# Will this change to a Trainium2 kernel pass its check?

The kernel runs 3 model parts in a row (nomic, lumina, bloom560) on the 8 cores of one Trainium2 chip. It is written with Tile and Bass and kept as a source tree under src/, which a build step joins into one file. The check builds it, runs it in the instruction-level simulator with the race detector on, and compares the outputs with a reference. The source before the change passes.

## The change

~~~diff
--- a/src/common/attention.py
+++ b/src/common/attention.py
@@ -78,8 +78,9 @@
         self.turned = self.free["low", i % 2] = pipe.mark("tensor", last)
     def copy_rows(self, i, b):
         nc, pipe = self.nc, self.pipe
-        pipe.wait("scalar", self.turned)
-        made = pipe.mark("scalar", nc.scalar.copy(b.q[64:65, b.q0 : b.q0 + b.w], self.mix[i % 2][64:65, : b.w]))
+        engine, copy = ("vector", nc.vector.tensor_copy) if self.single else ("scalar", nc.scalar.copy)
+        pipe.wait(engine, self.turned)
+        made = pipe.mark(engine, copy(b.q[64:65, b.q0 : b.q0 + b.w], self.mix[i % 2][64:65, : b.w]))
         self.ready[i] = self.free["mix", i % 2] = made
     def next_st(self):
         slot = self.n_st % 2
@@ -123,7 +124,7 @@
             self.nc.tensor.matmul(self.mix[1][:], self.consts.ident, self.consts.low[:].rearrange("p m n -> p (m n)"), start=True, stop=True)
     def run(self, blocks):
         tiles, self.waiting = self.nk // P, []
-        turn_at = lambda i: tiles // 2 if i else tiles - 3
+        turn_at = lambda i: tiles - 4 if i else tiles - 3
         plan = []
         for i in range(1, len(blocks)):
             units, last = self.score_units(i, blocks[i]), turn_at(i - 1) - 3
@@ -146,6 +147,8 @@
                 self.end(i - 1, blocks[i - 1], (0, 2, 3).index(t))
             if t == turn_at(i) + 1 and i + 1 < len(blocks):
                 self.copy_rows(i + 1, blocks[i + 1])
+            if t in (1, 3):
+                take(g)
             if g + 2 < len(steps):
                 self.scores_t(*steps[g + 2])
             add()
--- a/src/lumina/ahead.py
+++ b/src/lumina/ahead.py
@@ -5,7 +5,7 @@
         self.own_mod, self.fold, self.vecs = own_mod, fold, vecs
         self.tables = tables.Tables(nc, arena, consts, nat, vecs)
     def hooks(self):
-        return {0: self._begin, 8: self._modulate, **self.tables.hooks(9), 17: self._columns, **self.fold.hooks(18)}
+        return {0: self._begin, **self.tables.hooks(4), 11: self._modulate, 17: self._columns, **self.fold.hooks(18)}
     def _begin(self):
         self.own_mod.multiply((0, 1))
         self.own_mod.load()
--- a/src/lumina/qkv.py
+++ b/src/lumina/qkv.py
@@ -3,7 +3,7 @@
 from src.lumina.config import BLOCK, COLS, HALF_CHUNKS, HEADS, TOKENS
 from src.lumina.fold import V
 TILES = ((2, "qk"), (1, "k"), (0, "q"))
-UNITS_BEHIND = {5: 1, 6: 1, 7: 1, 8: 1}
+UNITS_BEHIND = {5: 1, 6: 1, 7: 2}
 class Heads:
     def __init__(self, nc, arena, consts, x, fold, tables):
         self.nc, self.consts, self.x = nc, consts, x
@@ -85,6 +85,8 @@
         self.pv = att.mix[1][:, : 2 * COLS].rearrange("p (t n) -> p t n", t=2)
         att.n_score = 1
         for s in range(n + 3):
+            if 0 <= s - 3 < n:
+                self.place(s - 3)
             if 0 <= s - 1 < n:
                 self.norm(s - 1)
             if s < n:
@@ -93,13 +95,13 @@
                 self.rotate(s - 2)
             if 2 <= s < 2 + TOKENS // P // 2:
                 self.values(2 * (s - 2))
-            if 0 <= s - 3 < n:
-                self.place(s - 3)
-            if 0 <= s - 1 < n:
+            if s == n - 1:
                 self.apply(s - 1)
             att.free["score", 0], att.free["score", 1] = self.at("ln", n - 1), self.at("normed", n - 2)
             for _ in range(UNITS_BEHIND.get(s, 0)):
                 maxima.pop(0)()
+            if 0 <= s - 1 < n and s != n - 1:
+                self.apply(s - 1)
         for i in range(2):
             att.free["st", i] = self.marks["home1", n - 2 + i]
             att.free["prob", i], att.free["inv", i] = self.marks["turned", n - 1], self.marks["normed", n - 1]
--- a/src/nomic/attend.py
+++ b/src/nomic/attend.py
@@ -2,7 +2,6 @@
 from src.common.attention import Attention, Block, halves
 from src.common.kinds import ALU, BF, P
 from src.nomic.config import BLOCK, KEY_CHUNK, MAIN, QUERY_BLOCKS, REST, SCALE, SHARED_BLOCKS, TOKENS
-VALUES_BEHIND = (1, 3, 5)
 def _own_store(send, q0, w):
     n = REST if q0 < 256 else MAIN
     if q0 < 256:
@@ -32,10 +31,11 @@
     pipe.begin()
     with tc.tile_critical(name="n_att", done=pipe.done):
         att.begin()
-        for n, unit in enumerate(att.score_units(0, blocks[0])):
+        values = heads.values(att)
+        for unit in att.score_units(0, blocks[0]):
             unit()
-            if n in VALUES_BEHIND:
-                heads.values(att, VALUES_BEHIND.index(n))
+            next(values)
+        list(values)
         att.run(blocks)
         pipe.close(att.tiles() + [(v, ("tensor", "scalar")), (consts.mask, ("vector",)), *[(x, ("tensor", "vector", "scalar")) for x in q],
                                   *[(x, ("tensor", "vector")) for x in [*k, *twins[0], *twins[1]]],
--- a/src/nomic/qkv.py
+++ b/src/nomic/qkv.py
@@ -36,7 +36,7 @@
         span = slice(n0, n0 + w)
         homes = [x[0:64, span] for x in self.k] if which else [self.q[0][0:64, span], self.both[64:128, span]]
         for h, home in enumerate(homes):
-            (nc.scalar.copy if u % 2 else nc.vector.tensor_copy)(home, ps[64 * h : 64 * h + 64])
+            (nc.vector.tensor_copy if u in (2, 4) else nc.scalar.copy)(home, ps[64 * h : 64 * h + 64])
     def shared_half(self):
         nc, high = self.nc, slice(64, 128)
         for at, lo, hi, n in ((128, 256, 768, 512), (0, 0, 128, 128)):
@@ -44,16 +44,21 @@
             for i, first in enumerate((lo, hi)):
                 nc.tensor.matmul(ps[:], self.pick[high, i, high], self.both[high, first : first + n], start=i == 0, stop=i == 1)
             nc.scalar.copy(self.q[1][0:64, at : at + n], ps[:])
-    def values(self, att, g):
-        nc, pipe, t0, slot = self.nc, att.pipe, 4 * g, g % 2
-        n, ps = min(4, TILES - t0), att.mix[slot][:].rearrange("p (t n) -> p t n", n=P)
-        pipe.wait("tensor", att.free.get(("mix", slot)))
-        for t in range(n):
-            tok = slice((t0 + t) * P, (t0 + t + 1) * P)
-            last = project.accumulate(nc, ps[:, t, :], ((self.xt[:, c, tok], self.sel[2][:, c, :]) for c in range(CHUNKS)))
-        pipe.wait("scalar", pipe.mark("tensor", last))
-        nc.scalar.copy(self.v[:, t0 : t0 + n, 0, 0:64], ps[:, :n, 0:64])
-        att.free["mix", slot] = pipe.mark("scalar", nc.scalar.copy(self.v[:, t0 : t0 + n, 1, 64:128], ps[:, :n, 64:128]))
+    def values(self, att):
+        nc, pipe = self.nc, att.pipe
+        for t0 in range(0, TILES, 4):
+            slot, n = t0 // 4 % 2, min(4, TILES - t0)
+            ps = att.mix[slot][:].rearrange("p (t n) -> p t n", n=P)
+            pipe.wait("tensor", att.free.get(("mix", slot)))
+            for t in range(n):
+                tok = slice((t0 + t) * P, (t0 + t + 1) * P)
+                last = project.accumulate(nc, ps[:, t, :], ((self.xt[:, c, tok], self.sel[2][:, c, :]) for c in range(CHUNKS)))
+                if t < n - 1:
+                    yield
+            pipe.wait("scalar", pipe.mark("tensor", last))
+            nc.scalar.copy(self.v[:, t0 : t0 + n, 0, 0:64], ps[:, :n, 0:64])
+            att.free["mix", slot] = pipe.mark("scalar", nc.scalar.copy(self.v[:, t0 : t0 + n, 1, 64:128], ps[:, :n, 64:128]))
+            yield
     def run(self, tiles, raw, tables):
         nc = self.nc
         project.keep_warm(nc, self.arena, self.consts, "turn", 16, 1)
@@ -66,11 +71,14 @@
             for i in range(2):
                 nc.vector.tensor_scalar(self.pick[:, i, :], self.consts.ident, self.consts.mask[:, i : i + 1], None, ALU.mult)
         units = [(which, n) for which in (0, 1) for n in range(len(SPANS))]
+        project.keep_warm(nc, self.arena, self.consts, "turn", 20, 1)
         select(0)
         base.widen(0)
         self.project(*units[0])
         self.project(*units[1])
         select(1)
+        select(2)
+        pick()
         self.cos = base.turn(0, "tab")
         base.widen(1)
         self.project(*units[2])
@@ -84,9 +92,6 @@
                 self.project(*units[u + 4])
             if u:
                 self.place(u - 1, *units[u - 1])
-            if u == 1:
-                pick()
             if u == 3:
                 self.shared_half()
-                select(2)
 
~~~

## Review

The diff moves place before norm, and apply behind the maxima units except at s == n - 1, in the step loop of src/lumina/qkv.py. What do the step methods of Heads read, write and wait on, and which marks do they leave?

~~~text
$ cat -n src/lumina/qkv.py | sed -n '1,80p'
1	from src.common import project
2	from src.common.kinds import ACT, ALU, BF, P
3	from src.lumina.config import BLOCK, COLS, HALF_CHUNKS, HEADS, TOKENS
4	from src.lumina.fold import V
5	TILES = ((2, "qk"), (1, "k"), (0, "q"))
6	UNITS_BEHIND = {5: 1, 6: 1, 7: 1, 8: 1}
7	class Heads:
8	    def __init__(self, nc, arena, consts, x, fold, tables):
9	        self.nc, self.consts, self.x = nc, consts, x
10	        self.tables, self.mats, self.turns = tables.base.tables, tables.mats, tables.tile
11	        self.wf, self.bias, self.bv = fold.out, fold.bias, fold.bv
12	        self.v = arena.tile("l_v", [P, TOKENS // P, HEADS, 128], BF)
13	        for h in range(HEADS):
14	            nc.gpsimd.memset(self.v[:, :, h, 0:64] if h == 1 else self.v[:, :, h, 64:128], 1.0)
15	        self.q, self.k = ([arena.tile(f"l_{key}{h}", [P, TOKENS], BF) for h in range(HEADS)] for key in "qk")
16	        for tile in self.q + self.k:
17	            nc.gpsimd.memset(tile[64:128, :], 0.0)
18	        for tile in self.k:
19	            nc.gpsimd.memset(tile[64:65, :], 1.0)
20	        self.eps = arena.eps[1e-6]
21	        self.homes = {"k": self.k[0:2], "q": self.q[0:2], "qk": (self.q[2], self.k[2])}
22	        self.units = [(at, gain, b) for at, gain in TILES for b in range(2)]
23	        self.marks = {}
24	    def at(self, what, u):
25	        return self.marks.get((what, u))
26	    def project(self, u):
27	        at, _, b = self.units[u]
28	        self.pipe.wait("tensor", self.at("normed", u - 3))
29	        out = self.ps[u % 3].rearrange("p (r n) -> p r n", n=BLOCK)
30	        for c in range(HALF_CHUNKS):
31	            last = self.nc.tensor.matmul(out, self.wf[:, c, 128 * at : 128 * at + 128], self.x[:, 4 * b : 4 * b + 4, c, :],
32	                                         start=c == 0, stop=c == HALF_CHUNKS - 1)
33	        self.pipe.wait("scalar", self.pipe.mark("tensor", last), self.at("ms", u - 2))
34	        one = self.nc.scalar.activation(self.sq[u % 2], self.ps[u % 3], ACT.Square, bias=self.bias[:, at : at + 1])
35	        self.marks["sq", u] = self.pipe.mark("scalar", one)
36	    def values(self, t0):
37	        nc, pipe, v = self.nc, self.pipe, self.v
38	        pipe.wait("tensor", self.at("v", t0 - 2))
39	        for t in range(2):
40	            pairs = [(self.x[:, t0 + t, c, :], self.wf[:, c, V]) for c in range(HALF_CHUNKS)]
41	            last = project.accumulate(nc, self.pv[:, t, :], pairs + [(self.consts.ones_b[0:1, :], self.bv[0:1, :])])
42	        pipe.wait("scalar", pipe.mark("tensor", last))
43	        parts = self.pv.rearrange("p t (h e) -> p t h e", e=64)
44	        nc.scalar.copy(v[:, t0 : t0 + 2, 0:3:2, 0:64], parts[:, :, 0:3:2, :])
45	        self.marks["v", t0] = pipe.mark("scalar", nc.scalar.copy(v[:, t0 : t0 + 2, 1, 64:128], parts[:, :, 1, :]))
46	    def norm(self, u):
47	        nc, pipe, i = self.nc, self.pipe, u % 2
48	        pipe.wait("tensor", self.marks["sq", u], self.at("ln", u - 2))
49	        self.marks["ms", u] = pipe.mark("tensor", nc.tensor.matmul(self.ms[i], self.consts.head_mean, self.sq[i], start=True, stop=True))
50	        pipe.wait("scalar", self.marks["ms", u], self.at("normed", u - 2))
51	        self.marks["ln", u] = pipe.mark("scalar", nc.scalar.activation(self.rms[i], self.ms[i], ACT.Ln, bias=self.eps))
52	        pipe.wait("scalar", self.marks["ln", u])
53	        self.marks["rms", u] = pipe.mark("scalar", nc.scalar.activation(self.rms[i], self.rms[i], ACT.Exp, scale=-0.5))
54	    def apply(self, u):
55	        nc, pipe, i = self.nc, self.pipe, u % 2
56	        pipe.wait("vector", self.marks["rms", u])
57	        at = self.units[u][0]
58	        one = nc.vector.scalar_tensor_tensor(self.nrm[i], self.ps[u % 3], self.bias[:, at : at + 1], self.rms[i], ALU.add, ALU.mult)
59	        self.marks["normed", u] = pipe.mark("vector", one)
60	    def rotate(self, u):
61	        nc, pipe, i = self.nc, self.pipe, u % 2
62	        _, gain, b = self.units[u]
63	        span = slice(512 * b, 512 * b + 512)
64	        pipe.wait("vector", self.marks["normed", u], self.at("turned", u - 2))
65	        for to, table in zip((self.a[i], self.b[i]), self.tables):
66	            one = nc.vector.tensor_tensor(to, self.nrm[i], table[:, span], ALU.mult)
67	        pipe.wait("tensor", pipe.mark("vector", one), self.at("home0", u - 2), self.at("home1", u - 2))
68	        nc.tensor.matmul(self.turn[i], self.mats[gain][0], self.a[i], start=True, stop=False)
69	        one = nc.tensor.matmul(self.turn[i], self.mats[gain][1], self.b[i], start=False, stop=True)
70	        self.marks["turned", u] = pipe.mark("tensor", one)
71	    def place(self, u):
72	        nc, pipe, i = self.nc, self.pipe, u % 2
73	        _, gain, b = self.units[u]
74	        span = slice(512 * b, 512 * b + 512)
75	        for h, (engine, copy) in enumerate((("scalar", nc.scalar.copy), ("vector", nc.vector.tensor_copy))):
76	            pipe.wait(engine, self.marks["turned", u])
77	            one = copy(self.homes[gain][h][0:64, span], self.turn[i][64 * h : 64 * h + 64])
78	            self.marks[f"home{h}", u] = pipe.mark(engine, one)
79	    def run(self, att, maxima):
80	        n, self.pipe = len(self.units), att.pipe
~~~

Unit u uses ps[u % 3], and place, rotate and norm link through marks; apply(5) writes normed 5 on vector. The step loop also overwrites att.free for both score slots after each step. How do the attention units in src/common/attention.py take and release those slots, and which waits guard copy_rows?

~~~text
$ cat -n src/common/attention.py | sed -n '22,101p'
22	        self.probs = [arena.tile(f"{tag}_prob{i}", [P, nk // P, 512], BF) for i in range(1 if prob1 else 2)]
23	        self.prob = [[tile[:, t, :] for t in range(nk // P)] for tile in self.probs] + ([prob1] if prob1 else [])
24	        self.inv = [arena.tile(f"{tag}_inv{i}", [P, 512], F32) for i in range(2)]
25	        self.single = nk == chunk
26	        self.neg = None if self.single else arena.tile(tag + "_neg", [P, 2, nk // chunk, 4], F32)
27	        self.low = arena.tile(tag + "_low", [P, 2, 4], BF)
28	        self.maxima, self.ready, self.twinned = {}, {}, {}
29	        self.twins_free = None
30	        self.free = {}
31	        self.n_score = self.n_st = 0
32	        self.stored = {}
33	    def tiles(self):
34	        all3 = ("tensor", "vector", "scalar")
35	        out = [(t, ("tensor", "vector")) for t in self.score] + [(t, ("tensor", "vector", "scalar")) for t in self.probs]
36	        out += [(t, all3) for t in self.st]
37	        out += [(t, all3) for t in self.mix] + [(t, ("vector", "scalar")) for t in self.inv]
38	        out += [] if self.single else [(self.neg, ("vector",))]
39	        return out + [(self.low, ("tensor", "vector")), (self.consts.low, ("tensor",))]
40	    def score_units(self, i, b):
41	        def unit(t, c):
42	            slot = self.n_score % 2
43	            self.n_score += 1
44	            ps = self.score[slot]
45	            self.pipe.wait("tensor", self.free.get(("score", slot)))
46	            rows, half = slice(b.q0 + t * P, b.q0 + (t + 1) * P), self.chunk // 2
47	            both = ps[:].rearrange("p (h n) -> p h n", h=2)[:, :, :half]
48	            split = i > 0
49	            if split:
50	                self.pipe.wait("tensor", self.twinned[id(b.twin)])
51	            for h in range(2):
52	                part, k0 = slice(64 * h, 64 * h + 64) if split else slice(0, P), c * self.chunk + h * half
53	                q, k = (b.twin[0], b.twin[1][part, c * half : (c + 1) * half]) if split and h else (b.q, b.k[part, k0 : k0 + half])
54	                last = self.nc.tensor.matmul(both[:, h], q[part, rows], k, start=True, stop=True)
55	            self.pipe.wait("vector", self.pipe.mark("tensor", last), self.free.get(("low", i % 2)) if self.single else None)
56	            out = self.low[:, i % 2, t : t + 1] if self.single else self.neg[:, i % 2, c, t : t + 1]
57	            best = self.nc.vector.reduce_max(out, both, AX.XY, negate=True)
58	            self.free["score", slot] = self.maxima[i] = self.pipe.mark("vector", best)
59	        return [lambda t=t, c=c: unit(t, c) for c in range(self.nk // self.chunk) for t in range(b.w // P)]
60	    def make_twin(self, b):
61	        half = self.chunk // 2
62	        q, k = (x[64:128, :] for x in b.twin)
63	        src = b.k[0:64, :].rearrange("p (c h n) -> p c h n", h=2, n=half)[:, :, 1]
64	        self.pipe.wait("vector", self.twins_free)
65	        self.nc.vector.tensor_copy(q, b.q[0:64, :])
66	        last = self.nc.vector.tensor_copy(k.rearrange("p (c n) -> p c n", n=half), src)
67	        self.twinned[id(b.twin)] = self.pipe.mark("vector", last)
68	    def rows(self, i, b):
69	        nc, pipe, n, ps = self.nc, self.pipe, b.w // P, self.mix[i % 2]
70	        low, made = self.low[:, i % 2, :n], self.maxima[i]
71	        if not self.single:
72	            neg = self.neg[:, i % 2]
73	            pipe.wait("vector", made, self.free.get(("low", i % 2)))
74	            made = pipe.mark("vector", nc.vector.tensor_tensor(low, neg[:, 0, :n], neg[:, 1, :n], ALU.min))
75	        pipe.wait("tensor", made, self.free.get(("mix", i % 2)))
76	        for t in range(n):
77	            last = nc.tensor.matmul(ps[64:65, t * P : (t + 1) * P], low[:, t : t + 1], self.consts.ident, start=True, stop=True)
78	        self.turned = self.free["low", i % 2] = pipe.mark("tensor", last)
79	    def copy_rows(self, i, b):
80	        nc, pipe = self.nc, self.pipe
81	        pipe.wait("scalar", self.turned)
82	        made = pipe.mark("scalar", nc.scalar.copy(b.q[64:65, b.q0 : b.q0 + b.w], self.mix[i % 2][64:65, : b.w]))
83	        self.ready[i] = self.free["mix", i % 2] = made
84	    def next_st(self):
85	        slot = self.n_st % 2
86	        self.n_st += 1
87	        self.pipe.wait("tensor", self.free.get(("st", slot)))
88	        return slot, self.st[slot]
89	    def scores_t(self, i, b, t):
90	        slot, ps = self.next_st()
91	        self.pipe.wait("tensor", self.ready[i])
92	        one = self.nc.tensor.matmul(ps[:, : b.w], b.k[:, t * P : (t + 1) * P], b.q[:, b.q0 : b.q0 + b.w], start=True, stop=True)
93	        self.waiting.append((slot, self.pipe.mark("tensor", one)))
94	    def step(self, i, b, t, tiles):
95	        nc, pipe, (slot, done) = self.nc, self.pipe, self.waiting.pop(0)
96	        mix, prob = self.mix[i % 2], self.prob[i % 2]
97	        pipe.wait("scalar", done, self.free.get(("prob", i % 2)) if t == 0 else None)
98	        made = pipe.mark("scalar", nc.scalar.activation(prob[t][:, : b.w], self.st[slot][:, : b.w], ACT.Exp, scale=self.scale))
99	        self.free["st", slot] = made
100	        def add():
101	            pipe.wait("tensor", made, self.free.get(("mix", i % 2)) if t == 0 else None)
~~~

The loop of run in src/common/attention.py gained a take at t 1 and 3 and a new turn_at. How are plan, take, turn and copy_rows sequenced there, and which deadlines does the plan honour?

~~~text
$ cat -n src/common/attention.py | sed -n '102,175p'
102	            last = nc.tensor.matmul(mix[:, : b.w], b.v(t), prob[t][:, : b.w], start=t == 0, stop=t == tiles - 1)
103	            if t == tiles - 1:
104	                self.free["prob", i % 2] = pipe.mark("tensor", last)
105	        return add
106	    def end(self, i, b, part):
107	        nc, pipe, (good, sums) = self.nc, self.pipe, halves(b.top)
108	        mix, inv = self.mix[i % 2], self.inv[i % 2]
109	        if part == 0:
110	            pipe.wait("scalar", self.free["prob", i % 2], self.free.get(("inv", i % 2)))
111	            self.inverted = pipe.mark("scalar", nc.scalar.activation(inv[good, : b.w], mix[sums, : b.w], ACT.Ln))
112	        elif part == 1:
113	            pipe.wait("scalar", self.inverted)
114	            self.inverted = pipe.mark("scalar", nc.scalar.activation(inv[good, : b.w], inv[good, : b.w], ACT.Exp, scale=-1.0))
115	        else:
116	            pipe.wait("vector", self.inverted)
117	            last = pipe.mark("vector", b.store(nc.vector, mix[good, : b.w], inv[good, : b.w]))
118	            self.free["mix", i % 2] = self.free["inv", i % 2] = last
119	            self.stored[id(b.home)] = (b.home, last)
120	    def begin(self, warm=0):
121	        self.nc.scalar.preload_act_table_set(EXP_SET)
122	        for _ in range(warm):
123	            self.nc.tensor.matmul(self.mix[1][:], self.consts.ident, self.consts.low[:].rearrange("p m n -> p (m n)"), start=True, stop=True)
124	    def run(self, blocks):
125	        tiles, self.waiting = self.nk // P, []
126	        turn_at = lambda i: tiles // 2 if i else tiles - 3
127	        plan = []
128	        for i in range(1, len(blocks)):
129	            units, last = self.score_units(i, blocks[i]), turn_at(i - 1) - 3
130	            first = tiles if i > 1 else last + 2
131	            plan += [(tiles * (i - 1) + last - (len(units) - 1 - n) * first // len(units), unit) for n, unit in enumerate(units)]
132	            if all(b.twin is not blocks[i].twin for b in blocks[1:i]):
133	                plan.insert(max(0, len(plan) - len(units) - 2), (plan[max(0, len(plan) - len(units) - 2)][0], lambda b=blocks[i]: self.make_twin(b)))
134	        def take(g):
135	            while plan and plan[0][0] <= g:
136	                plan.pop(0)[1]()
137	        self.rows(0, blocks[0])
138	        self.copy_rows(0, blocks[0])
139	        steps = [(i, b, t) for i, b in enumerate(blocks) for t in range(tiles)]
140	        for step in steps[:2]:
141	            self.scores_t(*step)
142	        take(-1)
143	        for g, (i, b, t) in enumerate(steps):
144	            add = self.step(i, b, t, tiles)
145	            if i and t in (0, 2, 3):
146	                self.end(i - 1, blocks[i - 1], (0, 2, 3).index(t))
147	            if t == turn_at(i) + 1 and i + 1 < len(blocks):
148	                self.copy_rows(i + 1, blocks[i + 1])
149	            if g + 2 < len(steps):
150	                self.scores_t(*steps[g + 2])
151	            add()
152	            take(g)
153	            if t == turn_at(i) and i + 1 < len(blocks):
154	                self.rows(i + 1, blocks[i + 1])
155	        for part in range(3):
156	            self.end(i, b, part)
157	def bufs(make, tag, nk, chunk, first, last, probs=2):
158	    out = [make(f"{tag}_prob{i}", nk // P * 1024, first, last) for i in range(probs)]
159	    out += [make(f"{tag}_inv{i}", 2048, first, last) for i in range(2)]
160	    out += [] if nk == chunk else [make(tag + "_neg", 8 * (nk // chunk) * 4, first, last)]
161	    return out + [make(tag + "_low", 16, first, last)]
~~~

Slots of score are waited through att.free, which a unit sets to its own reduce_max mark; in run, copy_rows comes before the next scores_t, and a unit with i above 0 reads twins. Which PSUM tiles does the step loop of Heads in src/lumina/qkv.py share with those slots, and in what order did it issue norm, project, apply, place and maxima?

~~~text
$ cat -n src/lumina/qkv.py | sed -n '79,125p'
79	    def run(self, att, maxima):
80	        n, self.pipe = len(self.units), att.pipe
81	        self.sq, self.nrm, self.a, self.b = (att.prob[0][2 * i : 2 * i + 2] for i in range(4))
82	        self.rms = [tile[:] for tile in att.inv]
83	        self.ms, self.turn = [att.score[0][:, 512 * i : 512 * i + 512] for i in range(2)], [t[:] for t in att.st]
84	        self.ps = [att.score[1][:, 0:512], att.score[1][:, 512:1024], att.mix[0][:]]
85	        self.pv = att.mix[1][:, : 2 * COLS].rearrange("p (t n) -> p t n", t=2)
86	        att.n_score = 1
87	        for s in range(n + 3):
88	            if 0 <= s - 1 < n:
89	                self.norm(s - 1)
90	            if s < n:
91	                self.project(s)
92	            if 0 <= s - 2 < n:
93	                self.rotate(s - 2)
94	            if 2 <= s < 2 + TOKENS // P // 2:
95	                self.values(2 * (s - 2))
96	            if 0 <= s - 3 < n:
97	                self.place(s - 3)
98	            if 0 <= s - 1 < n:
99	                self.apply(s - 1)
100	            att.free["score", 0], att.free["score", 1] = self.at("ln", n - 1), self.at("normed", n - 2)
101	            for _ in range(UNITS_BEHIND.get(s, 0)):
102	                maxima.pop(0)()
103	        for i in range(2):
104	            att.free["st", i] = self.marks["home1", n - 2 + i]
105	            att.free["prob", i], att.free["inv", i] = self.marks["turned", n - 1], self.marks["normed", n - 1]
106	        att.twins_free = self.marks["home0", n - 1]
107	        att.free["mix", 0], att.free["mix", 1] = self.marks["normed", n - 1], self.marks["v", TOKENS // P - 2]
108	    def tiles(self):
109	        return (
110	            [(t, ("tensor", "vector", "scalar")) for t in [*self.q, *self.k, self.x, self.wf]]
111	            + [(t, ("vector",)) for t in self.tables] + [(t, ("tensor",)) for t in (self.turns, self.bv, self.consts.ones_b)]
112	            + [(self.v, ("tensor", "scalar")), (self.bias, ("scalar", "vector")), (self.consts.eps, ("scalar",))]
113	        )
~~~

The printed loop is the one before the change. Copying rows moves from scalar to vector when single is true, so who calls close, and where are wait and mark of the pipe and twins_free of Attention defined?

~~~text
$ grep -rnE 'close\(|def wait|def mark|twins_free|class Pipe|copy_rows|single|chunk=|score_units|Attention\(' src
src/schedule.py:149:        def wait():
src/common/norm.py:15:    def close(self, eps, load=True):
src/common/norm.py:25:    return stats.close(eps, load)
src/common/pipe.py:2:class Pipe:
src/common/pipe.py:11:    def mark(self, engine, inst):
src/common/pipe.py:15:    def wait(self, engine, *marks):
src/common/pipe.py:20:    def close(self, tiles, early=()):
src/common/attention.py:25:        self.single = nk == chunk
src/common/attention.py:26:        self.neg = None if self.single else arena.tile(tag + "_neg", [P, 2, nk // chunk, 4], F32)
src/common/attention.py:29:        self.twins_free = None
src/common/attention.py:38:        out += [] if self.single else [(self.neg, ("vector",))]
src/common/attention.py:40:    def score_units(self, i, b):
src/common/attention.py:55:            self.pipe.wait("vector", self.pipe.mark("tensor", last), self.free.get(("low", i % 2)) if self.single else None)
src/common/attention.py:56:            out = self.low[:, i % 2, t : t + 1] if self.single else self.neg[:, i % 2, c, t : t + 1]
src/common/attention.py:64:        self.pipe.wait("vector", self.twins_free)
src/common/attention.py:71:        if not self.single:
src/common/attention.py:79:    def copy_rows(self, i, b):
src/common/attention.py:129:            units, last = self.score_units(i, blocks[i]), turn_at(i - 1) - 3
src/common/attention.py:138:        self.copy_rows(0, blocks[0])
src/common/attention.py:148:                self.copy_rows(i + 1, blocks[i + 1])
src/nomic/mix.py:26:        self.moments = self.stats.close(EPS, load)
src/nomic/attend.py:27:    att = Attention(arena, pipe, consts, "n", TOKENS, KEY_CHUNK, SCALE)
src/nomic/attend.py:35:        for n, unit in enumerate(att.score_units(0, blocks[0])):
src/nomic/attend.py:40:        pipe.close(att.tiles() + [(v, ("tensor", "scalar")), (consts.mask, ("vector",)), *[(x, ("tensor", "vector", "scalar")) for x in q],
src/lumina/mix.py:17:    def close(self, g):
src/lumina/mix.py:26:        ps = total.close(g)
src/lumina/mix.py:32:    mean, rstd = stats.close(EPS)
src/lumina/attend.py:15:    att = Attention(arena, pipe, consts, "l", TOKENS, TOKENS, SCALE, [flat[:, 512 * t : 512 * t + 512] for t in range(TOKENS // P)])
src/lumina/attend.py:26:        maxima = att.score_units(0, blocks[0])
src/lumina/attend.py:32:        pipe.close(att.tiles() + heads.tiles() + [(kt, ("tensor", "vector"))], att.stored.values())
src/lumina/qkv.py:106:        att.twins_free = self.marks["home0", n - 1]
~~~

The units at s 5, 6 and 7 find slots guarded by normed 4, ln 5 and the vector work of rotate(5). Open: att.free for st at line 104 names home1 (vector) alone, though home0 is a scalar copy of the same turn tile; the scalar copy_rows stood between. What do wait and mark in Pipe, found by the grep, really emit?

~~~text
$ cat -n src/common/pipe.py | sed -n '1,40p'
1	ENGINES = ("tensor", "vector", "scalar")
2	class Pipe:
3	    def __init__(self, tc, name):
4	        self.nc = tc.nc
5	        self.sems = {e: tc.alloc_semaphore(f"{name}_{e}") for e in ENGINES}
6	        self.begin()
7	    def begin(self):
8	        self.count = dict.fromkeys(ENGINES, 0)
9	        self.seen = {e: dict.fromkeys(ENGINES, 0) for e in ENGINES}
10	        self.done = {}
11	    def mark(self, engine, inst):
12	        inst.then_inc(self.sems[engine], 1)
13	        self.count[engine] += 1
14	        return engine, self.count[engine]
15	    def wait(self, engine, *marks):
16	        for mark in marks:
17	            if mark is not None and self.seen[engine][mark[0]] < mark[1]:
18	                getattr(self.nc, engine).wait_ge(self.sems[mark[0]], mark[1])
19	                self.seen[engine][mark[0]] = mark[1]
20	    def close(self, tiles, early=()):
21	        for engine in ENGINES:
22	            mine = [tile[:] for tile, engines in tiles if engine in engines]
23	            if self.count[engine]:
24	                self.done[(self.sems[engine], self.count[engine])] = mine
25	        for tile, (engine, count) in early:
26	            self.done.setdefault((self.sems[engine], count), []).append(tile[:])
~~~

The same grep pointed to src/lumina/attend.py for the Attention of this model, its maxima and its close. What runs between the last step of Heads.run and att.run, and is there another tensor wait on scalar?

~~~text
$ cat -n src/lumina/attend.py | sed -n '1,45p'
1	from src.common import exchange
2	from src.common.attention import Attention, Block, halves
3	from src.common.kinds import ALU, BF, P
4	from src.lumina.config import BLOCK, HEADS, QUERY_BLOCKS, SCALE, TOKENS
5	WARM = 14
6	def _store(send, top, q0, w):
7	    good, _ = halves(top)
8	    out = send[good, q0 // BLOCK : (q0 + w) // BLOCK, :]
9	    cut = lambda x: x.rearrange("p (s n) -> p s n", n=BLOCK)
10	    return lambda vector, mix, inv: vector.tensor_tensor(out, cut(mix), cut(inv), ALU.mult)
11	def attend(nc, tc, arena, pipe, consts, heads):
12	    q, k, v = heads.q, heads.k, heads.v
13	    send = [arena.tile(f"l_send{h}", [P if h == 1 else 64, 8, BLOCK], BF) for h in range(HEADS)]
14	    flat = heads.x[:].rearrange("p r c n -> p (r c n)")
15	    att = Attention(arena, pipe, consts, "l", TOKENS, TOKENS, SCALE, [flat[:, 512 * t : 512 * t + 512] for t in range(TOKENS // P)])
16	    kt = arena.tile("l_kt", [P, HEADS, TOKENS // 2], BF)
17	    wf = heads.wf[:].rearrange("p c n -> p (c n)")
18	    twins = [(wf[:, h * TOKENS : (h + 1) * TOKENS], kt[:, h, :]) for h in range(HEADS)]
19	    blocks = [
20	        Block(q[h], k[h], lambda t, h=h: v[:, t, h, :], q0, w, h != 1, _store(send[h], h != 1, q0, w), send[h], twins[h])
21	        for h in (2, 0, 1) for q0, w in QUERY_BLOCKS[h]
22	    ]
23	    pipe.begin()
24	    with tc.tile_critical(name="l_att", done=pipe.done):
25	        att.begin(WARM)
26	        maxima = att.score_units(0, blocks[0])
27	        with nc.named_scope("l_qkv"):
28	            heads.run(att, maxima)
29	        for unit in maxima:
30	            unit()
31	        att.run(blocks)
32	        pipe.close(att.tiles() + heads.tiles() + [(kt, ("tensor", "vector"))], att.stored.values())
33	    recv = [arena.tile(f"l_recv{i}", [P if i == 0 else 64, 8, BLOCK], BF) for i in range(2)]
34	    groups = [[(recv[1][:], send[2][:])], [(recv[0][0:64], send[0][:]), (recv[0][64:128], send[1][64:128])]]
35	    return recv, exchange.all_to_all(tc, groups, "R p S n -> S p R n")
~~~

The new values generator is in the diff. Which twins and tiles does the other model use?

~~~text
$ cat -n src/nomic/attend.py | sed -n '1,50p'
1	from src.common import exchange
2	from src.common.attention import Attention, Block, halves
3	from src.common.kinds import ALU, BF, P
4	from src.nomic.config import BLOCK, KEY_CHUNK, MAIN, QUERY_BLOCKS, REST, SCALE, SHARED_BLOCKS, TOKENS
5	VALUES_BEHIND = (1, 3, 5)
6	def _own_store(send, q0, w):
7	    n = REST if q0 < 256 else MAIN
8	    if q0 < 256:
9	        out = send[:, q0 // REST : (q0 + w) // REST, MAIN:BLOCK]
10	    else:
11	        out = send[:, (q0 - 256) // MAIN : (q0 - 256 + w) // MAIN, 0:MAIN]
12	    cut = lambda x: x.rearrange("p (s n) -> p s n", n=n)
13	    return lambda vector, mix, inv: vector.tensor_tensor(out, cut(mix), cut(inv), ALU.mult)
14	def _shared_store(send, q0, mask):
15	    n, cols = (REST, slice(MAIN, BLOCK)) if q0 == 0 else (MAIN, slice(0, MAIN))
16	    good, _ = halves(False)
17	    cut = lambda x: x.rearrange("p (s n) -> p s n", n=n)
18	    def store(vector, mix, inv):
19	        for half in range(2):
20	            out, keep = send[good, 4 * half : 4 * half + 4, cols], mask[good, half : half + 1]
21	            last = vector.scalar_tensor_tensor(out, cut(mix), keep, cut(inv), ALU.mult, ALU.mult)
22	        return last
23	    return store
24	def attend(nc, tc, arena, pipe, consts, heads):
25	    q, k, v = heads.q, heads.k, heads.v
26	    send = [arena.tile("n_send0", [64, 8, BLOCK], BF), arena.tile("n_send1", [P, 8, BLOCK], BF)]
27	    att = Attention(arena, pipe, consts, "n", TOKENS, KEY_CHUNK, SCALE)
28	    twins = [(arena.tile(f"n_q{h}t", q[h].shape, BF), arena.tile(f"n_k{h}t", [P, TOKENS // 2], BF)) for h in range(2)]
29	    blocks = [Block(q[0], k[0], lambda t: v[:, t, 0, :], q0, w, True, _own_store(send[0], q0, w), send[0], twins[0]) for q0, w in QUERY_BLOCKS]
30	    blocks += [Block(q[1], k[1], lambda t: v[:, t, 1, :], q0, w, False, _shared_store(send[1], q0, consts.mask), send[1], twins[1])
31	               for q0, w in SHARED_BLOCKS]
32	    pipe.begin()
33	    with tc.tile_critical(name="n_att", done=pipe.done):
34	        att.begin()
35	        for n, unit in enumerate(att.score_units(0, blocks[0])):
36	            unit()
37	            if n in VALUES_BEHIND:
38	                heads.values(att, VALUES_BEHIND.index(n))
39	        att.run(blocks)
40	        pipe.close(att.tiles() + [(v, ("tensor", "scalar")), (consts.mask, ("vector",)), *[(x, ("tensor", "vector", "scalar")) for x in q],
41	                                  *[(x, ("tensor", "vector")) for x in [*k, *twins[0], *twins[1]]],
42	                                  *[(x, ("tensor",)) for x in [heads.xt, heads.sel[2]]]], att.stored.values())
43	    recv = arena.tile("n_recv", [P, 8, BLOCK], BF)
44	    exchange.all_to_all(tc, [[(recv[0:64], send[0][:]), (recv[64:128], send[1][64:128])]], "R p S n -> S p R n")
45	    return recv
~~~

The diff moves select(2) and pick earlier in src/nomic/qkv.py, adds a keep_warm and changes the engines of the copies in place. Which tiles do select and pick write?

~~~text
$ cat -n src/nomic/qkv.py | sed -n '1,80p'
1	from src.common import project, rope
2	from src.common.kinds import ALU, BF, P
3	from src.nomic import inputs
4	from src.nomic.config import CHUNKS, HALF, TILES, TOKENS
5	SPANS = ((0, 512), (512, 512), (1024, 256))
6	class Heads:
7	    def __init__(self, nc, arena, consts):
8	        self.nc, self.arena, self.consts = nc, arena, consts
9	        self.xt = arena.tile("n_xt", [P, CHUNKS, TOKENS], BF)
10	        self.sel = [arena.tile(f"n_ws{k}", [P, CHUNKS, 128], BF) for k in "qkv"]
11	        self.k = [arena.tile(f"n_k{i}", [P, TOKENS], BF) for i in range(2)]
12	        self.q = [arena.tile("n_q0", [P, TOKENS], BF), arena.tile("n_q1", [P, HALF], BF)]
13	        self.both = arena.tile("n_qall", [P, TOKENS], BF)
14	        for tile in self.q + self.k:
15	            nc.gpsimd.memset(tile[64:128, :], 0.0)
16	        for tile in self.k:
17	            nc.gpsimd.memset(tile[64:65, :], 1.0)
18	        self.v = arena.tile("n_v", [P, TILES, 2, 128], BF)
19	        nc.gpsimd.memset(self.v[:, :, 0, 64:128], 1.0)
20	        nc.gpsimd.memset(self.v[:, :, 1, 0:64], 1.0)
21	        self.pick = arena.tile("n_pick", [P, 2, P], BF)
22	        self.raw, self.rotated = {}, {}
23	    def project(self, which, n):
24	        nc, (n0, w) = self.nc, SPANS[n]
25	        ps = self.arena.bank("qk", [P, w])
26	        project.accumulate(nc, ps[:], ((self.sel[which][:, c, :], self.xt[:, c, n0 : n0 + w]) for c in range(CHUNKS)))
27	        self.raw[which, n] = self.arena.tile("n_raw", [P, 512], BF, bufs=4)
28	        nc.scalar.copy(self.raw[which, n][:, :w], ps[:])
29	    def rotate(self, which, n):
30	        nc, (n0, w) = self.nc, SPANS[n]
31	        span = slice(n0, n0 + w)
32	        raw = self.raw[which, n][:, :w]
33	        ps = self.rotated[which, n] = rope.turn(nc, self.arena, self.consts, "n", raw, self.cos[:, span], self.sin[:, span], w)
34	    def place(self, u, which, n):
35	        nc, (n0, w), ps = self.nc, SPANS[n], self.rotated[which, n]
36	        span = slice(n0, n0 + w)
37	        homes = [x[0:64, span] for x in self.k] if which else [self.q[0][0:64, span], self.both[64:128, span]]
38	        for h, home in enumerate(homes):
39	            (nc.scalar.copy if u % 2 else nc.vector.tensor_copy)(home, ps[64 * h : 64 * h + 64])
40	    def shared_half(self):
41	        nc, high = self.nc, slice(64, 128)
42	        for at, lo, hi, n in ((128, 256, 768, 512), (0, 0, 128, 128)):
43	            ps = self.arena.bank("qk", [64, n])
44	            for i, first in enumerate((lo, hi)):
45	                nc.tensor.matmul(ps[:], self.pick[high, i, high], self.both[high, first : first + n], start=i == 0, stop=i == 1)
46	            nc.scalar.copy(self.q[1][0:64, at : at + n], ps[:])
47	    def values(self, att, g):
48	        nc, pipe, t0, slot = self.nc, att.pipe, 4 * g, g % 2
49	        n, ps = min(4, TILES - t0), att.mix[slot][:].rearrange("p (t n) -> p t n", n=P)
50	        pipe.wait("tensor", att.free.get(("mix", slot)))
51	        for t in range(n):
52	            tok = slice((t0 + t) * P, (t0 + t + 1) * P)
53	            last = project.accumulate(nc, ps[:, t, :], ((self.xt[:, c, tok], self.sel[2][:, c, :]) for c in range(CHUNKS)))
54	        pipe.wait("scalar", pipe.mark("tensor", last))
55	        nc.scalar.copy(self.v[:, t0 : t0 + n, 0, 0:64], ps[:, :n, 0:64])
56	        att.free["mix", slot] = pipe.mark("scalar", nc.scalar.copy(self.v[:, t0 : t0 + n, 1, 64:128], ps[:, :n, 64:128]))
57	    def run(self, tiles, raw, tables):
58	        nc = self.nc
59	        project.keep_warm(nc, self.arena, self.consts, "turn", 16, 1)
60	        for t in range(TILES):
61	            inputs.turn_x(nc, self.arena, self.consts, tiles, self.xt, t)
62	            project.keep_warm(nc, self.arena, self.consts, "turn", 4, 1)
63	        select = lambda i: inputs.select_heads(nc, self.consts, raw, self.sel, i)
64	        base = rope.Tables(nc, self.arena, self.consts, "n", tables)
65	        def pick():
66	            for i in range(2):
67	                nc.vector.tensor_scalar(self.pick[:, i, :], self.consts.ident, self.consts.mask[:, i : i + 1], None, ALU.mult)
68	        units = [(which, n) for which in (0, 1) for n in range(len(SPANS))]
69	        select(0)
70	        base.widen(0)
71	        self.project(*units[0])
72	        self.project(*units[1])
73	        select(1)
74	        self.cos = base.turn(0, "tab")
75	        base.widen(1)
76	        self.project(*units[2])
77	        self.project(*units[3])
78	        self.consts.finish()
79	        self.sin = base.turn(1, "tab")
80	        for u in range(len(units) + 1):
~~~

Pipe.wait emits just the named mark, so line 104 leaves home0 uncovered; src/lumina/attend.py puts nothing but the empty remainder or leftover maxima before att.run. The diff also moves pick ahead of consts.finish(): where are mask and finish set?

~~~text
$ grep -rnE '\.mask\b|def finish|def hooks|def select_heads|def bank|def keep_warm|banks|QUERY_BLOCKS =|^TOKENS|twins|home0|def multiply|own_mod|\.base\b' src
src/bloom560/config.py:1:TOKENS, DIM, CHUNKS = 16, 1024, 8
src/schedule.py:2:from src.banks import BANKS, STAGES
src/schedule.py:43:        tc.tile_pool(name="banks", bufs=1, space=bass.MemoryType.PSUM) as psum,
src/schedule.py:63:        own_mod = l_mod.OwnPart(nc, arena, stream, ins)
src/schedule.py:64:        own_mod.load()
src/schedule.py:75:        own_mod.activate(l_vecs)
src/schedule.py:89:        ahead = l_ahead.Ahead(nc, tc, arena, consts, own_mod, fold, l_tables.load(arena, stream, ins), l_vecs)
src/schedule.py:110:        gate_a = l_mod.gate(nc, arena, own_mod.every, "a", l_config.GATE_A)
src/schedule.py:134:        gate_m = l_mod.gate(nc, arena, own_mod.every, "m", l_config.GATE_M)
src/schedule.py:138:        def finish_rest():
src/common/transpose.py:3:def tokens_to_features(nc, arena, consts, banks, x, out, gain, bias, first=0):
src/common/transpose.py:6:        ps = arena.bank(banks[g % len(banks)], [P, GROUP, n], BF)
src/common/arena.py:36:    def __init__(self, tc, sbuf, psum, bufs, banks, stages):
src/common/arena.py:39:        self.banks, self.untaken = banks, {b.name for b in bufs}
src/common/arena.py:44:    def bank(self, name, shape, dtype=F32):
src/common/arena.py:45:        first, size, slots = self.banks[name]
src/common/project.py:11:def keep_warm(nc, arena, consts, bank, n, mats=4):
src/common/consts.py:35:        self.mask = arena.tile("c_mask", [P, 2], F32)
src/common/consts.py:37:        nc.gpsimd.dma_start(out=self.mask[:], in_=masks[bass.ds(self.pid, 1), :].squeeze(0).partition_broadcast(P))
src/common/consts.py:47:    def finish(self):
src/common/attention.py:29:        self.twins_free = None
src/common/attention.py:64:        self.pipe.wait("vector", self.twins_free)
src/common/glu.py:39:            banks = {i: arena.bank(bank if i - tiles[0] < 2 else f"{bank}{i}", [P, 2, n]) for i in tiles}
src/common/glu.py:41:                for i, ps in banks.items():
src/common/glu.py:44:            for i, ps in banks.items():
src/nomic/mix.py:27:def turned(nc, arena, consts, tag, hat, cols, banks, first=0):
src/nomic/mix.py:29:    transpose.tokens_to_features(nc, arena, consts, banks, hat[:], x1t, cols["g_a"], cols["b_a"], first)
src/nomic/config.py:1:TOKENS, DIM, HIDDEN = 1280, 768, 3072
src/nomic/config.py:7:QUERY_BLOCKS = ((256, 512), (768, 512), (0, 256))
src/nomic/inputs.py:21:def select_heads(nc, consts, raw, sel, i):
src/nomic/inputs.py:23:    nc.vector.tensor_scalar(own, raw[:, :, 0:64], consts.mask[:, 0:1], None, ALU.mult)
src/nomic/inputs.py:24:    nc.vector.scalar_tensor_tensor(own, raw[:, :, 64:128], consts.mask[:, 1:2], own, ALU.mult, ALU.add)
src/nomic/rest.py:39:    def finish(self, rows):
src/nomic/attend.py:28:    twins = [(arena.tile(f"n_q{h}t", q[h].shape, BF), arena.tile(f"n_k{h}t", [P, TOKENS // 2], BF)) for h in range(2)]
src/nomic/attend.py:29:    blocks = [Block(q[0], k[0], lambda t: v[:, t, 0, :], q0, w, True, _own_store(send[0], q0, w), send[0], twins[0]) for q0, w in QUERY_BLOCKS]
src/nomic/attend.py:30:    blocks += [Block(q[1], k[1], lambda t: v[:, t, 1, :], q0, w, False, _shared_store(send[1], q0, consts.mask), send[1], twins[1])
src/nomic/attend.py:40:        pipe.close(att.tiles() + [(v, ("tensor", "scalar")), (consts.mask, ("vector",)), *[(x, ("tensor", "vector", "scalar")) for x in q],
src/nomic/attend.py:41:                                  *[(x, ("tensor", "vector")) for x in [*k, *twins[0], *twins[1]]],
src/nomic/qkv.py:67:                nc.vector.tensor_scalar(self.pick[:, i, :], self.consts.ident, self.consts.mask[:, i : i + 1], None, ALU.mult)
src/lumina/config.py:1:TOKENS, HALF_DIM, DIM, HIDDEN = 1024, 768, 1536, 4096
(60 lines in all)
~~~

The diff moves the tables hooks to 4 and _modulate to 11 in src/lumina/ahead.py. Do any keys of the dictionary now collide?

~~~text
$ cat -n src/lumina/ahead.py | sed -n '1,40p'
1	from src.lumina import modulation, tables
2	class Ahead:
3	    def __init__(self, nc, tc, arena, consts, own_mod, fold, nat, vecs):
4	        self.nc, self.tc, self.arena, self.consts = nc, tc, arena, consts
5	        self.own_mod, self.fold, self.vecs = own_mod, fold, vecs
6	        self.tables = tables.Tables(nc, arena, consts, nat, vecs)
7	    def hooks(self):
8	        return {0: self._begin, 8: self._modulate, **self.tables.hooks(9), 17: self._columns, **self.fold.hooks(18)}
9	    def _begin(self):
10	        self.own_mod.multiply((0, 1))
11	        self.own_mod.load()
12	    def _modulate(self):
13	        self.own_mod.multiply((2, 3))
14	        self.own_mod.share(self.tc, self.consts, self.vecs)
15	    def _columns(self):
16	        self.mod, scale_a, self.scale_m = modulation.columns(self.nc, self.arena, self.consts, self.own_mod.every)
17	        self.fold.begin(scale_a, *modulation.shift_low(self.nc, self.arena, self.mod))
~~~

The hooks of Tables are built by the module that src/lumina/ahead.py, named in the diff, calls. Which steps do hooks(4) fill?

~~~text
$ cat -n src/lumina/tables.py | sed -n '1,60p'
1	from src.common import rope
2	from src.common.kinds import ALU, BF, P
3	from src.lumina.config import TOKENS
4	GAINS = ("q", "k", "qk")
5	def load(arena, stream, ins):
6	    return rope.load_tables(arena, stream, "l", ins["lumina_cos"], ins["lumina_sin"], TOKENS)
7	class Tables:
8	    def __init__(self, nc, arena, consts, nat, vecs):
9	        self.nc, self.consts, self.vecs, self.mats = nc, consts, vecs, {}
10	        self.base = rope.Tables(nc, arena, consts, "l", nat, pairs=True)
11	        self.tile = arena.tile("l_turns", [P, len(GAINS), 2, P], BF)
12	    def scale(self):
13	        for i, key in enumerate(GAINS):
14	            self.mats[key] = [self.tile[:, i, j, :] for j in range(2)]
15	            for to, mat in zip(self.mats[key], (self.consts.ident, self.consts.turn_pair)):
16	                self.nc.vector.tensor_scalar(to, mat, self.vecs[key], None, ALU.mult)
17	    def hooks(self, t):
18	        steps = [lambda i=i, h=h: self.base.widen(i, h) for i in range(2) for h in range(2)]
19	        steps += [lambda i=i: self.base.turn(i) for i in range(2)] + [self.scale]
20	        return {t + n: step for n, step in enumerate(steps)}
~~~

tables.hooks(4) fills keys 4 to 10, so _modulate at 11 does not collide; mask is loaded by DMA at src/common/consts.py:37, but finish and the banks were not read and stay open. The heaviest hazard is the lost wait on the scalar copy home0. Does the check report an unordered access to an st tile?

## Verdict

1. The change moves copy_rows to vector where single is true; src/lumina/attend.py:15 passes nk == chunk, so this concerns lumina.
2. place (src/lumina/qkv.py:75-78) reads turn[i], which is att.st[i] (line 83), with two engines: home0 on scalar, home1 on vector. Line 104 releases st with home1 alone.
3. Before, the scalar copy_rows(0) followed home0(4) and home0(5) in scalar order, and scores_t waited for its mark through ready[0] (src/common/attention.py:83, 91), which covered both copies.
4. Now ready[0] is a vector mark. rows(0) waits for vector marks. Pipe.wait emits just the named mark. Place(4) and place(5) run at s 7 and 8; the last home0 mark that a tensor wait names is home0(3), in rotate(5), and it is already covered by the wait for ln 5 of the unit at s 6. Vector waits for twins_free in make_twin, which take(-1) runs after the first two scores_t. So scores_t overwrites st[0] and st[1] with nothing ordering it after home0(4) and home0(5): a data race.
5. Score slots: at s 5 normed 4 exists through the explicit apply(4); at s 6 ln 5 exists; at s 7 rotate(5) makes tensor wait for vector work behind both earlier reductions. rows(0) waits for the last reduction. Closed.
6. Early take and turn_at tiles - 4: rows still follows the units, and copy_rows precedes scores_t. Hooks 4 to 10 and 11 do not collide.
7. Open, weighed lower: bank slots of keep_warm, consts.finish against pick, the inputs of the hooks moved earlier.

Forecast: data race.

## The check

~~~text
tile_stack_nomic_lumina_bloom560.py: 45 modules, 1996 lines
E   concourse.bass_interp.WorkerRaceCondition: Worker process crashed during simulation: 1 (exit code 1), 2 (exit code 1), 3 (exit code 1), 4 (exit code 1), 5 (exit code 1), 6 (exit code 1), 7 (exit code 1), 8 (exit code 1)
E   Worker 1 raised bass_rust.PsumBankConflict: PSUM bank conflict (core 0): PE WRITE(st0_2926) and the earlier Activation READ(st0_2926) both use PSUM bank 4, partitions 0-31, and nothing orders them: the earlier instruction is Activation instruction #183 and engine PE is only synchronized with Activation instructions through #182. Two engines may not access one 2048-byte PSUM bank within the same 32-partition quadrant at the same time, reads included and whether or not their bytes overlap (here partitions 0-63 on Activation and 0-127 on PE): the bank is one single-ported RAM per partition and the hardware does not arbitrate. On trn2 the NEFF runs to completion and NRT reports TRAINIUM_NC_ERROR_TYPE_PSUM_COLLISION (NRT_EXEC_COMPLETED_WITH_ERR, code 1004), a colliding read can return corrupted data and a colliding Activation or DVE write is mostly dropped; measured for every pairing of a PE write, an Activation read or write and a DVE read or write in one block, clean across quadrants and across banks. Order the two with a semaphore wait, or put them on different banks. (neuron-cc's 
E   Prior Instruction I-3176 : ACT TensorCopy wait:S[DMASW1_88]>=48 out=[dt.bfloat16@l_q0_2549_set:[[1024, 64], [1, 512]]] in=[dt.float32@st0_2926_set:[[512, 64], [1, 512]]]  update:S[att_scalar]++1 layer=timed_kernel/l_att/l_qkv
E   Current Instruction I-3203 :  PE Matmult wait:S[att_vector]>=65 out=[dt.float32@st0_2926_set:[[512, 128], [1, 512]]] in=[dt.bfloat16@l_q2_2551_set:[[1024, 128], [1, 512]], dt.bfloat16@l_k2_2554_set:[[1024, 128], [1, 128]]] start_tensor_calc=True stop_tensor_calc=True tile_size=(128, 128) tile_position=(0, 0)  update:S[att_tensor]++1 layer=timed_kernel/l_att
E   Prior READ AP: PhysicalAccessPattern(ap=[[512, 64], [1, 512]], offset=0, dtype=dt.float32, dynamic_ap_info=None, memref='st0_2926', memsetref='st0_2926_set', shape_register=None, bass_ap=None)
E   Current WRITE AP: PhysicalAccessPattern(ap=[[512, 128], [1, 512]], offset=0, dtype=dt.float32, dynamic_ap_info=None, memref='st0_2926', memsetref='st0_2926_set', shape_register=None, bass_ap=None)
E   Prior Instruction Traceback:
E     File "test_sim_stack_nomic_lumina_bloom560.py", line 1161, in test_tile_stack_nomic_lumina_bloom560
E       _rtest()
E     File "test_sim_stack_nomic_lumina_bloom560.py", line 867, in test_tile_stack_nomic_lumina_bloom560
E       _ret = tile_stack_nomic_lumina_bloom560_kernel(tc, ins, outs)
E     File "src/main.py:17, in tile_stack_nomic_lumina_bloom560_kernel
E       schedule__run(tc, ins, outs)
E     File "src/schedule.py:50, in schedule__run
E       schedule___layers(nc, tc, arena, stream, consts, common_pipe__Pipe(tc, "att"), ins, outs, tiles)
E     File "src/schedule.py:125, in schedule___layers
E       recv, sent = lumina_attend__attend(nc, tc, arena, pipe, consts, heads)
E     File "src/lumina/attend.py:28, in lumina_attend__attend
E       heads.run(att, maxima)
E     File "src/lumina/qkv.py:89, in run
E       self.place(s - 3)
E     File "src/lumina/qkv.py:77, in place
E       one = copy(self.homes[gain][h][0:64, span], self.turn[i][64 * h : 64 * h + 64])
E   Current Instruction Traceback:
E     File "test_sim_stack_nomic_lumina_bloom560.py", line 1161, in test_tile_stack_nomic_lumina_bloom560
E       _rtest()
E     File "test_sim_stack_nomic_lumina_bloom560.py", line 867, in test_tile_stack_nomic_lumina_bloom560
E       _ret = tile_stack_nomic_lumina_bloom560_kernel(tc, ins, outs)
E     File "src/main.py:17, in tile_stack_nomic_lumina_bloom560_kernel
E       schedule__run(tc, ins, outs)
E     File "src/schedule.py:50, in schedule__run
E       schedule___layers(nc, tc, arena, stream, consts, common_pipe__Pipe(tc, "att"), ins, outs, tiles)
E     File "src/schedule.py:125, in schedule___layers
E       recv, sent = lumina_attend__attend(nc, tc, arena, pipe, consts, heads)
E     File "src/lumina/attend.py:31, in lumina_attend__attend
E       att.run(blocks)
E     File "src/common/attention.py:142, in run
E       self.scores_t(*step)
E     File "src/common/attention.py:93, in scores_t
E       one = self.nc.tensor.matmul(ps[:, : b.w], b.k[:, t * common_kinds__P : (t + 1) * common_kinds__P], b.q[:, b.q0 : b.q0 + b.w], start=True, stop=True)
E   (The other workers' errors are in this exception's `raised`, and on stderr.)
1 failed
~~~

## Finding the cause

The run showed the race: a PE matmul of scores_t, waiting on att_vector 65, against scalar instruction 183, the home0 copy of place. A cure should let the st slots wait for both copies. Which lines of src/ set or read the st entries, the ready marks or home marks?

~~~text
$ grep -rnE '"st"|next_st|\.ready|home[01{]|twins_free' src
src/common/attention.py:28:        self.maxima, self.ready, self.twinned = {}, {}, {}
src/common/attention.py:29:        self.twins_free = None
src/common/attention.py:64:        self.pipe.wait("vector", self.twins_free)
src/common/attention.py:84:        self.ready[i] = self.free["mix", i % 2] = made
src/common/attention.py:85:    def next_st(self):
src/common/attention.py:88:        self.pipe.wait("tensor", self.free.get(("st", slot)))
src/common/attention.py:91:        slot, ps = self.next_st()
src/common/attention.py:92:        self.pipe.wait("tensor", self.ready[i])
src/common/attention.py:100:        self.free["st", slot] = made
src/lumina/qkv.py:67:        pipe.wait("tensor", pipe.mark("vector", one), self.at("home0", u - 2), self.at("home1", u - 2))
src/lumina/qkv.py:78:            self.marks[f"home{h}", u] = pipe.mark(engine, one)
src/lumina/qkv.py:106:            att.free["st", i] = self.marks["home1", n - 2 + i]
src/lumina/qkv.py:108:        att.twins_free = self.marks["home0", n - 1]
~~~

The grep showed three places that touch the st entries: attention.py lines 88 and 100, and qkv.py line 106, which stores home1 alone. The patch lets an st entry hold several marks. Does the check then find any other unordered access?

The message names a PE write of st0 by scores_t (src/common/attention.py:93) against the Activation read of st0 by place (src/lumina/qkv.py:77), with PE synchronized through Activation #182 and the copy being #183. Both halves of a turn tile are copied out, home0 on scalar and home1 on vector, yet src/lumina/qkv.py:106 hands over home1 alone as the mark that frees st. The wait on ready[0] used to be on a scalar mark made behind home0(4) and home0(5) in scalar order, so it covered them by chance. The new line of the change, which picks vector and tensor_copy when self.single is true, made ready[0] a vector mark (the printed wait on att_vector 65), and the cover was lost for st0 and likewise for st1.

~~~diff
--- a/src/common/attention.py
+++ b/src/common/attention.py
@@ -85,7 +85,7 @@
     def next_st(self):
         slot = self.n_st % 2
         self.n_st += 1
-        self.pipe.wait("tensor", self.free.get(("st", slot)))
+        self.pipe.wait("tensor", *self.free.get(("st", slot), ()))
         return slot, self.st[slot]
     def scores_t(self, i, b, t):
         slot, ps = self.next_st()
@@ -97,7 +97,7 @@
         mix, prob = self.mix[i % 2], self.prob[i % 2]
         pipe.wait("scalar", done, self.free.get(("prob", i % 2)) if t == 0 else None)
         made = pipe.mark("scalar", nc.scalar.activation(prob[t][:, : b.w], self.st[slot][:, : b.w], ACT.Exp, scale=self.scale))
-        self.free["st", slot] = made
+        self.free["st", slot] = (made,)
         def add():
             pipe.wait("tensor", made, self.free.get(("mix", i % 2)) if t == 0 else None)
             last = nc.tensor.matmul(mix[:, : b.w], b.v(t), prob[t][:, : b.w], start=t == 0, stop=t == tiles - 1)
--- a/src/lumina/qkv.py
+++ b/src/lumina/qkv.py
@@ -103,7 +103,7 @@
             if 0 <= s - 1 < n and s != n - 1:
                 self.apply(s - 1)
         for i in range(2):
-            att.free["st", i] = self.marks["home1", n - 2 + i]
+            att.free["st", i] = [self.marks[f"home{h}", n - 2 + i] for h in range(2)]
             att.free["prob", i], att.free["inv", i] = self.marks["turned", n - 1], self.marks["normed", n - 1]
         att.twins_free = self.marks["home0", n - 1]
         att.free["mix", 0], att.free["mix", 1] = self.marks["normed", n - 1], self.marks["v", TOKENS // P - 2]
~~~

The kernel likely passes: scores_t waits for home0(4) before st0 and home0(5) before st1, as well as for the vector copies, and copy_rows stays on vector. The waits name marks issued earlier, so no cycle of waits is expected from them.

~~~text
tile_stack_nomic_lumina_bloom560.py: 45 modules, 1996 lines
Relative error of output 0 in the simulator: 3.917e-03
Relative error of output 1 in the simulator: 4.541e-03
Relative error of output 2 in the simulator: 6.202e-03
1 passed
~~~

The fix was run again with one part left out at a time (lines of the changed kernel):
- src/common/attention.py:88: needed; without it: E   KeyError: ('scalar', 5)
- src/common/attention.py:100: needed; without it: E   KeyError: 's'
- src/lumina/qkv.py:106: needed; without it: E   KeyError: 'v'

## Why

In src/lumina/qkv.py, place copies the two halves of a turn tile, which is att.st, out on scalar (home0) and on vector (home1), but run released st with the home1 mark alone. Before the change, copy_rows in src/common/attention.py ran on scalar behind the home0 copies, so the wait of scores_t on ready[0] covered them. The change made that mark a vector one. The failing run reported a PsumBankConflict on st0: a PE matmul, synchronized with Activation through #182, against Activation copy #183. With both home marks in the st entries and copy_rows still on vector, the check passed. In these runs, the first scores_t writes to st held where waits, direct or through a later scalar mark, covered both copies, and failed where the scalar copy had neither.

Read before the verdict: src/lumina/qkv.py:1-80, src/common/attention.py:22-101, src/common/attention.py:102-175, src/lumina/qkv.py:79-125, src/common/pipe.py:1-40, src/lumina/attend.py:1-45, src/nomic/attend.py:1-50, src/nomic/qkv.py:1-80, src/lumina/ahead.py:1-40, src/lumina/tables.py:1-60.
